# Will this change to a Trainium2 kernel pass its check?

The kernel runs 3 model parts in a row (f5, fnetb, gmlpl) on the 8 cores of one Trainium2 chip. It is written with Tile and Bass and kept as a source tree under src/, which a build step joins into one file. The check builds it, runs it in the instruction-level simulator with the race detector on, and compares the outputs with a reference. The source before the change passes.

## The change

~~~diff
--- a/src/f5/config.py
+++ b/src/f5/config.py
@@ -37,8 +37,8 @@
     ("xT", 12288, "f5_mod", "f5_att"),
     ("wqkv", 6144, "start", "f5_qkv"), ("wqkv_m", 6144, "f5_front", "f5_att"), ("bqkv", 768, "start", "f5_qkv"),
     ("c_row", 1024, "f5_qkv", "f5_qkv"), ("c_col", 32, "f5_qkv", "f5_qkv"), ("c_v", 256, "f5_qkv", "f5_att"),
-    ("cs", 768, "start", "f5_mod"), ("csT", 1536, "f5_mod", "f5_mod"), ("rope", 768, "f5_mod", "f5_qkv"),
-    ("rope_f", 1536, "start", "f5_mod"), ("cosT", 1536, "f5_mod", "f5_qkv"), ("sinT", 1536, "f5_mod", "f5_qkv"),
+    ("cs", 768, "start", "f5_front"), ("csT", 1536, "f5_front", "f5_front"), ("rope", 768, "f5_front", "f5_qkv"),
+    ("rope_f", 1536, "start", "f5_front"), ("cosT", 1536, "f5_front", "f5_qkv"), ("sinT", 1536, "f5_front", "f5_qkv"),
     ("q_b", 1536, "f5_qkv", "f5_qkv"), ("k_b", 1536, "f5_qkv", "f5_qkv"),
     ("rope_c0", 768, "f5_qkv", "f5_qkv"), ("rope_c1", 768, "f5_qkv", "f5_qkv"),
     ("rope_s0", 768, "f5_qkv", "f5_qkv"), ("rope_s1", 768, "f5_qkv", "f5_qkv"),
--- a/src/f5/front.py
+++ b/src/f5/front.py
@@ -1,7 +1,7 @@
 from src.common import norms
 from src.common.env import ACT, ALU, BF, F32
 from src.f5 import config as C
-BY_ACT = (5,)
+BY_ACT = (3,)
 def statistics(env, x, i):
     nc = env.nc
     st = env.sb(f"x_st{i % 2}", [128, 2, 6], F32)
--- a/src/f5/layer.py
+++ b/src/f5/layer.py
@@ -12,9 +12,10 @@
         env.stream.lag = n
     return setter
 LOADS = [
-    ("start", "mod", modulation.load), *C.X.entries("f5_x")[:1], ("start", "rope", rope.load),
-    *C.WMOD.entries("f5_w_mod"), ("x1", "lag", lag(4)), *C.X.entries("f5_x")[1:], ("x1", "qkv", qkv.load), ("x1", "lag", lag(None)),
-    *C.WO.entries("f5_w_o"), *C.WUP.entries("f5_w_up"), ("f5_front", "own", rows), *C.WDOWN.entries("f5_w_down"),
+    ("start", "rope", rope.load), ("start", "mod", modulation.load), *C.X.entries("f5_x")[:1], *C.WMOD.entries("f5_w_mod"),
+    *C.X.entries("f5_x")[1:], ("x1", "qkv", qkv.load),
+    ("f5_mod", "lag", lag(2)), *C.WO.entries("f5_w_o"), ("f5_mod", "lag", lag(None)),
+    *C.WUP.entries("f5_w_up"), ("f5_front", "own", rows), *C.WDOWN.entries("f5_w_down"),
 ]
 def head(env, ex):
     w = env.w
@@ -22,22 +23,23 @@
     stage = front.run(env, w["x"])
     next(stage)
     sc = modulation.silu(env, w["mod"][0])
-    tables = rope.tables(env, *w["rope"])
     next(stage)
     heads = qkv.open_heads(env)
     rows = modulation.compute(env, ex, sc, w["wmod"], w["mod"][1])
     env.enter("f5_front")
     next(stage)
+    tables = rope.tables(env, *w["rope"])
     next(stage)
-    warm(env, 2)
+    next(stage)
     env.enter("f5_qkv")
     cols, scale = modulation.columns(env, rows)
-    wm, col, row_v = qkv.modulate(env, *w["qkv"], cols)
-    for _ in range(3):
+    wm, m0 = qkv.scale_rows(env, w["qkv"][0], cols)
+    for _ in range(2):
+        warm(env, 2)
         next(stage)
-        warm(env, 2)
+    warm(env, 2)
     xT = run_to_end(stage)
-    qkv.run(env, xT, wm, col, *tables, heads)
+    row_v = qkv.run(env, xT, wm, *w["qkv"], m0, *tables, heads)
     both = modulation.halves(env, rows)
     more = [lambda lo=lo: qkv.values(env, xT, wm, row_v, heads[2], lo, lo + 2, 6 + lo // 2 % 2) for lo in (0, 2, 4)]
     more.pop(0)()
--- a/src/f5/qkv.py
+++ b/src/f5/qkv.py
@@ -5,8 +5,8 @@
     env.stream.load(w, [(w[:, :, 128 * i:128 * i + 128], env.ins[f"f5_w_{name}"].rearrange("(k p) n -> p k n", p=128)) for i, name in enumerate("qkv")])
     env.stream.load(b, [(b[0:1, 128 * i:128 * i + 128], env.ins[f"f5_b_{name}"].rearrange("(a n) -> a n", a=1)) for i, name in enumerate("qkv")], env.nc.scalar)
     return w, b
-def modulate(env, w, b, cols):
-    nc, k = env.nc, env.consts
+def scale_rows(env, w, cols):
+    nc = env.nc
     g1 = env.sb("mod1", [128, 8], F32)
     nc.vector.tensor_scalar(g1[:], cols[:, 8:16], 1.0, None, ALU.add)
     m0 = env.sb("mod0", [128, 8])
@@ -17,6 +17,9 @@
             nc.scalar.activation(wm[:, i, :], w[:, i, :], ACT.Copy, scale=g1[:, i:i + 1])
         else:
             nc.vector.tensor_scalar(wm[:, i, :], w[:, i, :], g1[:, i:i + 1], None, ALU.mult)
+    return wm, m0
+def constants(env, w, b, m0):
+    nc, k = env.nc, env.consts
     ps = env.ps("c_ps", 0)
     for i in range(9):
         left, right = (k.ones[0:1, 0:1], b[0:1, :]) if i == 0 else (m0[:, i - 1:i], w[:, i - 1, :])
@@ -30,13 +33,16 @@
         nc.tensor.matmul(ps[:, i:i + 1], row[0:1, 128 * i:128 * i + 128], k.ones_f[0:1, 0:1], start=True, stop=True)
     col = env.sb("c_col", [128, 2], F32)
     nc.scalar.copy(col[:], ps[:, 0:2])
-    return wm, col, row_v
-def project(env, i, u, xT, wm, col, out):
+    return col, row_v
+def project(env, i, u, xT, wm):
     nc, at = env.nc, 384 * u
     ps = env.ps("qk_ps", 2 + (2 * i + u) % 2)
     for k in range(8):
         nc.tensor.matmul(ps[:, 0:384], wm[:, k, 128 * i:128 * i + 128], xT[:, k, at:at + 384], start=k == 0, stop=k == 7)
-    nc.scalar.activation(out[:, at:at + 384], ps[:, 0:384], ACT.Identity, bias=col[:, i:i + 1])
+    return ps
+def take(env, i, u, ps, col, out):
+    at = 384 * u
+    env.nc.scalar.activation(out[:, at:at + 384], ps[:, 0:384], ACT.Identity, bias=col[:, i:i + 1])
 def rotate(env, u, b, cosT, sinT, rot, heads, bank):
     nc, at = env.nc, 384 * u
     ps = env.ps("rot_ps", bank)
@@ -66,14 +72,17 @@
             nc.scalar.copy(k[h][64:128, lo:hi], env.consts.zeros[64:128, 0:hi - lo])
             nc.scalar.copy(k[h][64:65, lo:hi], env.consts.ones[64:65, 0:hi - lo])
     return q, k, v
-def run(env, xT, wm, col, cosT, sinT, rot, heads):
-    b = [env.sb(f"{name}_b", [128, C.T]) for name in "qk"]
-    project(env, 0, 0, xT, wm, col, b[0])
-    project(env, 0, 1, xT, wm, col, b[0])
-    rotate(env, 0, b[0], cosT, sinT, rot, heads[0], 4)
-    project(env, 1, 0, xT, wm, col, b[1])
-    rotate(env, 1, b[0], cosT, sinT, rot, heads[0], 5)
-    project(env, 1, 1, xT, wm, col, b[1])
-    rotate(env, 0, b[1], cosT, sinT, rot, heads[1], 4)
-    rotate(env, 1, b[1], cosT, sinT, rot, heads[1], 5)
+def run(env, xT, wm, w, b, m0, cosT, sinT, rot, heads):
+    out = [env.sb(f"{name}_b", [128, C.T]) for name in "qk"]
+    first = [project(env, 0, u, xT, wm) for u in range(2)]
+    col, row_v = constants(env, w, b, m0)
+    for u in range(2):
+        take(env, 0, u, first[u], col, out[0])
+    for u in range(2):
+        ps = project(env, 1, u, xT, wm)
+        rotate(env, u, out[0], cosT, sinT, rot, heads[0], 4 + u)
+        take(env, 1, u, ps, col, out[1])
+    for u in range(2):
+        rotate(env, u, out[1], cosT, sinT, rot, heads[1], 4 + u)
+    return row_v
 
--- a/src/f5/rope.py
+++ b/src/f5/rope.py
@@ -9,11 +9,11 @@
     for e in range(128):
         m[(e % 64) // 2, 128 + e] = 1.0
         m[32 + (e % 64) // 2, 256 + e] = 1.0
+    cs = env.sb("cs", [128, 6, 64])
+    env.stream.load(cs, [(cs[:, :, 32 * i:32 * i + 32], env.ins[name].rearrange("(i p) c -> p i c", p=128))
+                         for i, name in enumerate(("f5_cos", "f5_sin"))], nc.scalar)
     full = env.fp("rope_f", [128, 384])
     env.stream.load(full, [(full[:], nc.inline_tensor(m, name="rope_picks")[:, :])], nc.gpsimd)
-    cs = env.sb("cs", [128, 6, 64])
-    env.stream.load(cs, [(cs[:, :, 32 * i:32 * i + 32], env.ins[name].rearrange("(i p) c -> p i c", p=128))
-                         for i, name in enumerate(("f5_cos", "f5_sin"))], nc.gpsimd)
     return full, cs
 def tables(env, full, cs):
     nc = env.nc
~~~

## Review

The diff moves the loads of rope and mod, the call of rope.tables and the life ranges of cs, csT, rope and cosT. Which lines of src/ define or use the stream's lag, load, enter and those tile names?

~~~text
$ grep -rnE '\.lag|def load|def enter|"csT?"|"rope_f"|"rope"|"cosT"|"sinT"|rope\.|c_ps|qk_ps|rot_ps|def ps|def sb|def fp' src
src/gmlpl/tables.py:13:def load_token_weights(env):
src/common/stream.py:13:        self.n, self.gate, self.sent, self.lag = 0, None, [], None
src/common/stream.py:14:    def load(self, tile, pieces, engine=None, run=None):
src/common/stream.py:21:        behind = self.sent[-self.lag] if self.lag and engine is None else None
src/common/stream.py:57:    def load(self, env, src, stage=None, engine=None):
src/common/env.py:10:    def enter(self, stage):
src/common/env.py:14:    def sb(self, name, shape, dtype=BF):
src/common/env.py:16:    def fp(self, name, shape):
src/common/env.py:18:    def ps(self, name, bank, shape=(128, 512), dtype=F32):
src/fnetb/tables.py:5:def load_token_rows(env):
src/build.py:158:def load(name):
src/f5/config.py:40:    ("cs", 768, "start", "f5_mod"), ("csT", 1536, "f5_mod", "f5_mod"), ("rope", 768, "f5_mod", "f5_qkv"),
src/f5/config.py:41:    ("rope_f", 1536, "start", "f5_mod"), ("cosT", 1536, "f5_mod", "f5_qkv"), ("sinT", 1536, "f5_mod", "f5_qkv"),
src/f5/layer.py:12:        env.stream.lag = n
src/f5/layer.py:15:    ("start", "mod", modulation.load), *C.X.entries("f5_x")[:1], ("start", "rope", rope.load),
src/f5/layer.py:25:    tables = rope.tables(env, *w["rope"])
src/f5/rope.py:4:def load(env):
src/f5/rope.py:12:    full = env.fp("rope_f", [128, 384])
src/f5/rope.py:14:    cs = env.sb("cs", [128, 6, 64])
src/f5/rope.py:20:    rope = env.sb("rope", [128, 384])
src/f5/rope.py:25:    csT = env.sb("csT", [64, C.T])
src/f5/rope.py:28:    for i, name in enumerate(("cosT", "sinT")):
src/f5/block.py:6:def load_rows(env, group):
src/f5/qkv.py:3:def load(env):
src/f5/qkv.py:20:    ps = env.ps("c_ps", 0)
src/f5/qkv.py:28:    ps = env.ps("c_ps2", 1)
src/f5/qkv.py:36:    ps = env.ps("qk_ps", 2 + (2 * i + u) % 2)
src/f5/qkv.py:42:    ps = env.ps("rot_ps", bank)
src/f5/modulation.py:3:def load(env):
~~~

The stream's load is at src/common/stream.py line 14, and line 21 makes a load wait for self.sent[-self.lag] when lag is set and engine is None; the diff changes lag from 4 to 2 in another place. What does load add to sent, and what does it wait for?

~~~text
$ cat -n src/common/stream.py | sed -n '1,75p'
1	from concourse import mybir
2	RING = 24
3	RUN = 1024
4	BIAS_ROWS = {
5	    "bup0": (0, 0, 3072), "bout": (0, 3072, 1024), "bup": (32, 0, 2048), "bo": (32, 2048, 1024), "bdown": (32, 3072, 1024),
6	    "bdown0": (64, 0, 768), "b1up": (64, 768, 384), "b1down": (64, 1152, 768), "bside": (64, 1920, 384), "bgate": (64, 2304, 384),
7	}
8	BIAS_BYTES = 8192
9	class Stream:
10	    def __init__(self, env):
11	        self.env = env
12	        self.sems = [env.tc.alloc_semaphore(f"stream{i}") for i in range(RING)]
13	        self.n, self.gate, self.sent, self.lag = 0, None, [], None
14	    def load(self, tile, pieces, engine=None, run=None):
15	        if engine is self.env.nc.gpsimd:
16	            for dst, src in pieces:
17	                engine.dma_start(dst, src)
18	            return
19	        sem, gate, self.gate = self.sems[self.n % RING], self.gate, None
20	        total = 16 * len(pieces) + sum(n for s, n, _ in self.sent if s is sem)
21	        behind = self.sent[-self.lag] if self.lag and engine is None else None
22	        self.sent.append((sem, 16 * len(pieces), total))
23	        self.n += 1
24	        with self.env.tc.tile_critical(name=f"load{self.n}", done={(sem, 16 * len(pieces)): [tile[:]]}) as section:
25	            if gate is not None:
26	                info = mybir.DependencyInfo(mybir.DependencyClass.Sync, mybir.DependencyReason.DATA)
27	                self.env.tc.add_manual_dep(section, gate.ins.name, info, reason="the exchange has the DMA engines first")
28	            if behind is not None:
29	                self.env.nc.sync.wait_ge(behind[0], behind[2])
30	            for dst, src in pieces:
31	                (engine or self.env.nc.sync).dma_start(dst, src, max_dma_last_dim=run).then_inc(sem, 16)
32	    def hold(self, ins):
33	        self.gate = ins
34	    def row(self, name, src):
35	        line, at, width = BIAS_ROWS[name]
36	        view = self.env.bias_rows[line:line + 1, at:at + width]
37	        self.env.nc.sync.dma_start(view, src.rearrange("(a n) -> a n", a=1))
38	        return Row(view, self.env.consts.ones[line:line + 1, :])
39	class Row:
40	    def __init__(self, view, ones):
41	        self.view, self._ones = view, ones
42	    def __call__(self, col, width):
43	        return self.view[:, col:col + width]
44	    def ones(self, n):
45	        return self._ones[:, 0:n]
46	class Blocks:
47	    def __init__(self, name, n_k, width, step, first, last):
48	        self.name, self.n_k, self.width, self.step, self.last = name, n_k, width, step, last
49	        n = n_k // step
50	        self.first = [first] * n if isinstance(first, str) else first
51	        self.tiles = [None] * n
52	    def plan(self):
53	        return [(f"{self.name}.{i}", 2 * self.step * self.width, first, self.last) for i, first in enumerate(self.first)]
54	    def entries(self, key, engine=None):
55	        stages = list(dict.fromkeys(self.first))
56	        return [(stage, self.name, lambda env, stage=stage: self.load(env, env.ins[key], stage, engine)) for stage in stages]
57	    def load(self, env, src, stage=None, engine=None):
58	        for i, first in enumerate(self.first):
59	            if stage in (None, first):
60	                lo, tile = 128 * self.step * i, env.sb(f"{self.name}.{i}", [128, self.step, self.width])
61	                rows = src[lo:lo + 128 * self.step, :].rearrange("(k p) n -> p k n", p=128)
62	                run = None
63	                if self.step == 1 and self.width > RUN:
64	                    tile_view, rows = tile[:, 0, :], rows[:, 0, :]
65	                    run = max(r for r in (512, 768, 1024) if self.width % r == 0)
66	                env.stream.load(tile, [(tile[:] if run is None else tile_view, rows)], engine and getattr(env.nc, engine), run)
67	                self.tiles[i] = tile
68	        return self
69	    def __call__(self, k, col, width):
70	        return self.tiles[k // self.step][:, k % self.step, col:col + width]
71	def packed_row(env, name, key, groups, width):
72	    t = env.sb(name, [128, width])
73	    env.stream.load(t, [(t[:], env.ins[key].rearrange("(g a n) -> g a n", g=groups, a=1).to_broadcast([groups, 128 // groups, width]))])
74	    return t
~~~

Line 25 of src/f5/layer.py calls rope.tables, which the diff moves behind a front stage, and the earlier lines named csT at src/f5/rope.py line 25. Which engines and PSUM banks do the rope tables use, and on which queues are cs and rope_f loaded?

~~~text
$ cat -n src/f5/rope.py | sed -n '1,40p'
1	import numpy as np
2	from src.common.env import BF
3	from src.f5 import config as C
4	def load(env):
5	    nc = env.nc
6	    m = np.zeros((128, 384), np.float32)
7	    for i in range(64):
8	        m[2 * i + 1, 2 * i], m[2 * i, 2 * i + 1] = -1.0, 1.0
9	    for e in range(128):
10	        m[(e % 64) // 2, 128 + e] = 1.0
11	        m[32 + (e % 64) // 2, 256 + e] = 1.0
12	    full = env.fp("rope_f", [128, 384])
13	    env.stream.load(full, [(full[:], nc.inline_tensor(m, name="rope_picks")[:, :])], nc.gpsimd)
14	    cs = env.sb("cs", [128, 6, 64])
15	    env.stream.load(cs, [(cs[:, :, 32 * i:32 * i + 32], env.ins[name].rearrange("(i p) c -> p i c", p=128))
16	                         for i, name in enumerate(("f5_cos", "f5_sin"))], nc.gpsimd)
17	    return full, cs
18	def tables(env, full, cs):
19	    nc = env.nc
20	    rope = env.sb("rope", [128, 384])
21	    nc.gpsimd.tensor_copy(rope[:], full[:])
22	    ps = env.ps("cs_t", 4, (64, 6, 128), BF)
23	    for i in range(6):
24	        nc.tensor.transpose(ps[:, i, :], cs[:, i, :], env.consts.ident[:])
25	    csT = env.sb("csT", [64, C.T])
26	    nc.scalar.copy(csT[:], ps[:].rearrange("p a b -> p (a b)"))
27	    out = []
28	    for i, name in enumerate(("cosT", "sinT")):
29	        full = env.sb(name, [128, C.T])
30	        for u in range(2):
31	            ps = env.ps(f"{name}_{u}", 4 + 2 * i + u)
32	            nc.tensor.matmul(ps[:, 0:384], rope[0:64, 128 + 128 * i:256 + 128 * i], csT[:, 384 * u:384 * u + 384], start=True, stop=True)
33	            nc.scalar.copy(full[:, 384 * u:384 * u + 384], ps[:, 0:384])
34	        out.append(full)
35	    return out[0], out[1], rope[:, 0:128]
~~~

The diff sets BY_ACT in src/f5/front.py to (3,) and adds and moves next(stage) lines in src/f5/layer.py. How many yields does front.run have, and which PSUM banks and tiles does it touch between them?

~~~text
$ cat -n src/f5/front.py | sed -n '1,60p'
1	from src.common import norms
2	from src.common.env import ACT, ALU, BF, F32
3	from src.f5 import config as C
4	BY_ACT = (5,)
5	def statistics(env, x, i):
6	    nc = env.nc
7	    st = env.sb(f"x_st{i % 2}", [128, 2, 6], F32)
8	    for u in range(2):
9	        nc.vector.bn_stats(st[:, u, :], x(i, 512 * u, 512))
10	    mv = env.sb(f"x_mv{i % 2}", [128, 2], F32)
11	    nc.vector.bn_aggr(mv[:], st[:].rearrange("p a b -> p (a b)"))
12	    norms.rstd(env, mv[:, 1:2], mv[:, 1:2], C.EPS)
13	    return mv
14	def statistics_by_act(env, x, i):
15	    nc = env.nc
16	    junk, sums = env.sb(f"xhat{i % 2}", [128, C.D]), env.fp(f"x_sum{i % 2}", [128, 2])
17	    mv = env.sb(f"x_mv{i % 2}", [128, 2], F32)
18	    nc.scalar.activation(junk[:], x(i, 0, C.D), ACT.Identity, accum_out=sums[:, 0:1])
19	    nc.vector.tensor_scalar(mv[:, 0:1], sums[:, 0:1], 1.0 / C.D, None, ALU.mult)
20	    nc.vector.tensor_scalar(sums[:, 0:1], sums[:, 0:1], -1.0 / C.D, None, ALU.mult)
21	    nc.scalar.activation(junk[:], x(i, 0, C.D), ACT.Square, bias=sums[:, 0:1], accum_out=sums[:, 1:2])
22	    nc.vector.tensor_scalar(mv[:, 1:2], sums[:, 1:2], 1.0 / C.D, None, ALU.mult)
23	    norms.rstd(env, mv[:, 1:2], mv[:, 1:2], C.EPS)
24	    return mv
25	def turn(env, x, i, mv, xT):
26	    nc = env.nc
27	    xhat = env.sb(f"xhat{i % 2}", [128, C.D])
28	    nc.vector.tensor_scalar(xhat[:], x(i, 0, C.D), mv[:, 0:1], mv[:, 1:2], ALU.subtract, ALU.mult)
29	    ps = env.ps("x_t", 2 + i % 2, (128, 8, 128), BF)
30	    for j in range(8):
31	        nc.tensor.transpose(ps[:, j, :], xhat[:, 128 * j:128 * j + 128], env.consts.ident[:])
32	    nc.scalar.copy(xT[:, :, 128 * i:128 * i + 128], ps[:])
33	def run(env, x):
34	    xT = env.sb("xT", [128, 8, C.T])
35	    mv = statistics(env, x, 0)
36	    yield
37	    for i in range(6):
38	        ahead = None
39	        if i < 5:
40	            ahead = (statistics_by_act if i + 1 in BY_ACT else statistics)(env, x, i + 1)
41	        turn(env, x, i, mv, xT)
42	        mv = ahead
43	        yield
44	    return xT
~~~

front.run yields once after the first statistics and once per row group for six groups; BY_ACT (3,) puts statistics_by_act, with x_sum1 and xhat1, at i = 2, before f5_qkv is entered. The stream uses a ring of 24 semaphores. Which life stages and byte sizes does src/f5/config.py give x_sum1, cs, csT, rope and their neighbours?

~~~text
$ cat -n src/f5/config.py | sed -n '1,75p'
1	from src.common import ffn, norms
2	from src.common.cores import EIGHT
3	from src.common.env import BF, F32
4	from src.common.stream import Blocks
5	T, D, HID, HEADS, DH = 768, 1024, 2048, 2, 64
6	EPS = 1e-6
7	SHARDS = {
8	    "f5_w_mod": (None, EIGHT), "f5_b_mod": (EIGHT,),
9	    "f5_w_q": (None, EIGHT), "f5_w_k": (None, EIGHT), "f5_w_v": (None, EIGHT),
10	    "f5_b_q": (EIGHT,), "f5_b_k": (EIGHT,), "f5_b_v": (EIGHT,),
11	}
12	class Group:
13	    def __init__(self, name, first, n_sets):
14	        self.name, self.first, self.n_sets = name, first, n_sets
15	        self.slots = 2 * n_sets
16	        self.rows = 32 * n_sets
17	        self.G = 128 // self.rows
18	        self.W = D // self.G
19	LATE, EARLY = Group("late", 1, 2), Group("early", 0, 1)
20	WMOD = Blocks("wmod", 8, 768, 2, "x0", "f5_mod")
21	X = Blocks("x", 6, D, 1, ["start", "start", "x1", "x1", "x1", "x1"], "f5_qkv")
22	WO = Blocks("wo", 8, D, 4, "f5_mod", "f5_out")
23	WUP = Blocks("wup", 8, HID, 1, "f5_mod", "f5_early")
24	WDOWN = Blocks("wdown", 16, D, 4, "f5_front", "f5_early")
25	WEIGHTS = [WMOD, X, WO, WUP, WDOWN]
26	BUFFERS = {"mod_rows": ([16, 384], F32), "got_late": ([128, 4, 128], BF), "got_early": ([128, 2, 128], BF),
27	           "y_late_all": ([128, 4, 768], BF)}
28	REST_BUFFERS = {"y_early_all": ([128, 2, 1024], BF), "y_late_end": ([128, 4, 256], BF)}
29	PLAN = [
30	    ("condr", 256, "start", "f5_mod"), ("cond_t", 512, "start", "f5_mod"),
31	    ("cond_s", 512, "start", "f5_mod"), ("cond_c", 32, "start", "f5_mod"), ("bmod", 1536, "start", "f5_mod"),
32	    ("mod_mine", 1536, "start", "f5_mod"), ("mod_rows", 1536, "start", "f5_qkv"), ("mod_cols", 192, "f5_qkv", "f5_ffn"),
33	    ("mod_scale", 32, "f5_qkv", "f5_ffn"), ("mod_hl", 768, "f5_qkv", "f5_att"), ("mod_pick", 32, "f5_qkv", "f5_att"),
34	    ("mod1", 32, "f5_qkv", "f5_qkv"), ("mod0", 32, "f5_qkv", "f5_qkv"),
35	    ("xhat0", 2048, "f5_mod", "f5_qkv"), ("xhat1", 2048, "f5_mod", "f5_qkv"), ("x_st0", 64, "f5_mod", "f5_qkv"),
36	    ("x_st1", 64, "f5_mod", "f5_qkv"), ("x_mv0", 32, "f5_mod", "f5_qkv"), ("x_sum0", 32, "f5_mod", "f5_qkv"), ("x_sum1", 32, "f5_mod", "f5_qkv"), ("x_mv1", 32, "f5_mod", "f5_qkv"),
37	    ("xT", 12288, "f5_mod", "f5_att"),
38	    ("wqkv", 6144, "start", "f5_qkv"), ("wqkv_m", 6144, "f5_front", "f5_att"), ("bqkv", 768, "start", "f5_qkv"),
39	    ("c_row", 1024, "f5_qkv", "f5_qkv"), ("c_col", 32, "f5_qkv", "f5_qkv"), ("c_v", 256, "f5_qkv", "f5_att"),
40	    ("cs", 768, "start", "f5_mod"), ("csT", 1536, "f5_mod", "f5_mod"), ("rope", 768, "f5_mod", "f5_qkv"),
41	    ("rope_f", 1536, "start", "f5_mod"), ("cosT", 1536, "f5_mod", "f5_qkv"), ("sinT", 1536, "f5_mod", "f5_qkv"),
42	    ("q_b", 1536, "f5_qkv", "f5_qkv"), ("k_b", 1536, "f5_qkv", "f5_qkv"),
43	    ("rope_c0", 768, "f5_qkv", "f5_qkv"), ("rope_c1", 768, "f5_qkv", "f5_qkv"),
44	    ("rope_s0", 768, "f5_qkv", "f5_qkv"), ("rope_s1", 768, "f5_qkv", "f5_qkv"),
45	    ("q_a0", 1536, "f5_mod", "f5_att"), ("q_a1", 1536, "f5_mod", "f5_att"),
46	    ("k_a0", 1536, "f5_mod", "f5_att"), ("k_a1", 1536, "f5_mod", "f5_att"),
47	    ("v_a", 1568, "f5_mod", "f5_att"), ("neg_m", 32, "f5_att", "f5_att"),
48	    ("p0", 9216, "f5_att", "f5_att"), ("p1", 9216, "f5_att", "f5_att"), ("rec", 64, "f5_att", "f5_att"),
49	    ("y_late_all", 6144, "start", "fn1_mix"), ("y_late_end", 2048, "fn1_mix", "gm_in"), ("y_early_all", 4096, "fn1_mix", "gm_in"),
50	]
51	for _g, _b in ((LATE, "f5_ffn"), (EARLY, "f5_early")):
52	    _n, _w = _g.name, _g.W
53	    PLAN += [(f"gate_a_{_n}", 4 * _w, "f5_att", _b), (f"gate_f_{_n}", 4 * _w, "f5_att", _b), (f"x_{_n}", 2 * _w, "f5_front", _b),
54	             (f"mix_{_n}", 256 * _g.slots, "f5_att", "f5_out"), (f"got_{_n}", 256 * _g.slots, "start", "f5_out"),
55	             (f"mixT_{_n}", 16 * _g.rows, "f5_out", "f5_out"), (f"tmp_{_n}", 4 * _w, "f5_out", _b),
56	             (f"x1_{_n}", 4 * _w, "f5_out", _b), (f"h_{_n}", 2 * _w, "f5_out", _b), (f"hT_{_n}", 2 * _w, "f5_out", _b),
57	             (f"y_{_n}", 2 * _w, "f5_ffn", "gm_in")]
58	    PLAN += norms.plan(f"ln_{_n}", _g.G, "f5_out", _b) + ffn.plan(_n, 2 * _w, "f5_out", _b)
59	for _w in WEIGHTS:
60	    PLAN += _w.plan()
~~~

Lines 35 and 36 of src/f5/config.py keep xhat1 and x_sum1 from f5_mod to f5_qkv, so the act statistics at i = 2 fall inside their lives; csT, cs and rope_f now live through f5_front. Where in src/ is the stage order set, are LOADS run, and is the plan placed?

~~~text
$ grep -rnE 'LOADS|STAGES|PLAN\b|\.plan\(\)|\.enter\(|"x0"|SBUF|place\(|bank_of|\.lag\b|\.hold\(|warm' src
src/gmlpl/config.py:13:PLAN = [
src/gmlpl/config.py:25:    PLAN += _w.plan()
src/gmlpl/layer.py:2:from src.common.warm import warm
src/gmlpl/layer.py:4:LOADS = [
src/gmlpl/layer.py:14:    env.enter("gm_in")
src/gmlpl/layer.py:20:    env.enter("gm_mix")
src/gmlpl/layer.py:21:    warm(env, 4)
src/gmlpl/enter.py:2:from src.common.warm import warm
src/gmlpl/enter.py:15:    warm(env, 2)
src/gmlpl/spatial.py:2:from src.common.warm import warm
src/gmlpl/spatial.py:25:    warm(env, 8, 7)
src/schedule.py:6:from src.common.warm import warm
src/schedule.py:10:STAGES = ["start", "x0", "x1", "f5_mod", "f5_front", "f5_qkv", "f5_att", "f5_out", "f5_norm", "f5_ffn", "f5_early",
src/schedule.py:14:    plan = consts.PLAN + f5_config.PLAN + fnetb_config.PLAN + gmlpl_config.PLAN
src/schedule.py:16:        env = Env(tc, ins, outs, Arena(sbuf, psum, plan, STAGES, LIMIT))
src/schedule.py:18:        env.loads = f5.LOADS + [("f5_norm", "late consts", lambda env: env.consts.late(env))] + fnetb.LOADS + gmlpl.LOADS
src/schedule.py:22:                for stage in ("start", "x0", "x1"):
src/schedule.py:23:                    env.enter(stage)
src/schedule.py:26:                warm(env, 4)
src/schedule.py:28:                warm(env, 24)
src/schedule.py:33:    env.enter("fn1_ffn")
src/schedule.py:37:    warm(env, 18)
src/schedule.py:46:    warm(env, 10)
src/schedule.py:52:    warm(env, 6)
src/schedule.py:56:    warm(env, 8)
src/common/warm.py:2:def warm(env, n, bank=BANK, size=512):
src/common/warm.py:4:        ps, zeros = env.ps("warm", bank), env.consts.zeros
src/common/stream.py:13:        self.n, self.gate, self.sent, self.lag = 0, None, [], None
src/common/stream.py:21:        behind = self.sent[-self.lag] if self.lag and engine is None else None
src/common/consts.py:6:PLAN = [
src/common/norms.py:2:from src.common.warm import warm
src/common/norms.py:3:def stats(env, src, groups, tag, ps_bank, keep_warm=0):
src/common/norms.py:11:    warm(env, keep_warm)
src/fnetb/mixing.py:2:from src.common.warm import warm
src/fnetb/mixing.py:14:    env.stream.hold(landed)
src/fnetb/mixing.py:16:        env.enter(stage)
src/fnetb/mixing.py:21:    warm(env, 3)
src/fnetb/ffn_first.py:2:from src.common.warm import warm
src/fnetb/ffn_first.py:9:    warm(env, 2, 3)
src/fnetb/config.py:18:PLAN = [
(79 lines in all)
~~~

The grep did not print the placement, but it shows the stage list at src/schedule.py line 10, the Arena at line 16 and the stages start, x0 and x1 entered at lines 22 and 23. In which order do the stages run there, and what is around the call of the first layer and the exchange?

~~~text
$ cat -n src/schedule.py | sed -n '1,60p'
1	from src.common import consts
2	from src.common.arena import Arena
3	from src.common.env import Env
4	from src.common.exchange import round_of
5	from src.common.stream import Stream
6	from src.common.warm import warm
7	from src.f5 import config as f5_config, layer as f5
8	from src.fnetb import config as fnetb_config, layer as fnetb
9	from src.gmlpl import config as gmlpl_config, layer as gmlpl, tables as gmlpl_tables
10	STAGES = ["start", "x0", "x1", "f5_mod", "f5_front", "f5_qkv", "f5_att", "f5_out", "f5_norm", "f5_ffn", "f5_early",
11	          "fn0_mix", "fn0_ffn", "fn1_mix", "fn1_ffn", "fn1_early", "gm_in", "gm_mix", "gm_out", "end"]
12	LIMIT = 212800
13	def run(tc, ins, outs):
14	    plan = consts.PLAN + f5_config.PLAN + fnetb_config.PLAN + gmlpl_config.PLAN
15	    with tc.sbuf_pool(name="sbuf", bufs=1) as sbuf, tc.psum_pool(name="psum", bufs=1) as psum:
16	        env = Env(tc, ins, outs, Arena(sbuf, psum, plan, STAGES, LIMIT))
17	        env.stream = Stream(env)
18	        env.loads = f5.LOADS + [("f5_norm", "late consts", lambda env: env.consts.late(env))] + fnetb.LOADS + gmlpl.LOADS
19	        with tc.manual_schedule():
20	            with round_of(env, {**f5_config.BUFFERS, **fnetb_config.FIRST_BUFFERS}) as ex:
21	                env.consts = consts.Consts(env)
22	                for stage in ("start", "x0", "x1"):
23	                    env.enter(stage)
24	                every, late, early = f5.run(env, ex)
25	                y0 = every
26	                warm(env, 4)
27	                every, own = fnetb.first(env, ex, every, late, lambda: f5.store_late(env, y0))
28	                warm(env, 24)
29	            with round_of(env, {**f5_config.REST_BUFFERS, **fnetb_config.LAST_BUFFERS, **gmlpl_config.BUFFERS}) as ex:
30	                rows = fnetb.second_mixing(env, every, own)
31	                tail(env, ex, rows, late, early)
32	def tail(env, ex, x1, late, early):
33	    env.enter("fn1_ffn")
34	    hot, cold = fnetb.last(env, ex, 1, x1, (0, 1, 2, 3, 4)), fnetb.last(env, ex, 0, x1, (5, 6, 0, 1, 5))
35	    next(hot)
36	    next(cold)
37	    warm(env, 18)
38	    next(hot)
39	    next(hot)
40	    env.w["pos"] = gmlpl_tables.token_weights(env, *env.w["gm_pos"])
41	    next(cold)
42	    y1 = next(hot)
43	    gm = gmlpl.run(env, ex, y1)
44	    next(gm)
45	    next(cold)
46	    warm(env, 10)
47	    f5.send_rest(ex, late, early)
48	    next(gm)
49	    next(hot, None)
50	    next(gm)
51	    f5.store_rest(env, ex)
52	    warm(env, 6)
53	    next(gm)
54	    next(cold)
55	    next(cold, None)
56	    warm(env, 8)
57	    for g in (1, 0):
58	        fnetb.store_set(env, ex, g)
59	    next(gm, None)
~~~

src/schedule.py joins the LOADS part by part at line 18; then, under manual_schedule, it builds the constants before it enters start, x0 and x1. The open hazards are reuse of a ring semaphore now that cs takes a slot, PSUM banks 4 to 7 and SBUF placement. Which lines issue stream loads or allocate PSUM outside the files already read?

~~~text
$ grep -rnE 'stream\.load|packed_row\(|stream\.row|class Arena|def (enter|place|get|take|fit|compute|columns|halves|silu|load)\b|^BANK|env\.ps\("(mod|cond|c_|v_|hl|pick|cols)|RING|\.entries\(' src
src/gmlpl/tables.py:9:        out += [w.load(env, ins["gmlpl_w_in0"][:, cols]), env.stream.row(row, ins["gmlpl_b_in0"][cols])]
src/gmlpl/tables.py:12:    return C.WOUT.load(env, env.ins["gmlpl_w_out0"]), env.stream.row("bout", env.ins["gmlpl_b_out0"])
src/gmlpl/tables.py:15:    env.stream.load(w, [(w[:], env.ins["gmlpl_w_pos0"].rearrange("(p q) s -> p q s", q=2))])
src/gmlpl/tables.py:17:    env.stream.load(b, [(b[:], env.ins["gmlpl_b_pos0"].rearrange("(p q) a -> a q p", q=2))])
src/gmlpl/tables.py:31:    g_in = packed_row(env, "g_in", "gmlpl_g_a0", 4, 256)
src/gmlpl/tables.py:32:    b_in = packed_row(env, "b_in", "gmlpl_b_a0", 4, 256)
src/gmlpl/tables.py:33:    return g_in, b_in, packed_row(env, "g_s", "gmlpl_g_s0", 1, C.MINE), packed_row(env, "b_s", "gmlpl_b_s0", 1, C.MINE)
src/common/warm.py:1:BANK = 7
src/common/arena.py:4:BANK = 2048
src/common/arena.py:5:def fit(plan, stages, order):
src/common/arena.py:29:class Arena:
src/common/stream.py:2:RING = 24
src/common/stream.py:12:        self.sems = [env.tc.alloc_semaphore(f"stream{i}") for i in range(RING)]
src/common/stream.py:14:    def load(self, tile, pieces, engine=None, run=None):
src/common/stream.py:19:        sem, gate, self.gate = self.sems[self.n % RING], self.gate, None
src/common/stream.py:57:    def load(self, env, src, stage=None, engine=None):
src/common/stream.py:66:                env.stream.load(tile, [(tile[:] if run is None else tile_view, rows)], engine and getattr(env.nc, engine), run)
src/common/stream.py:71:def packed_row(env, name, key, groups, width):
src/common/stream.py:73:    env.stream.load(t, [(t[:], env.ins[key].rearrange("(g a n) -> g a n", g=groups, a=1).to_broadcast([groups, 128 // groups, width]))])
src/common/consts.py:27:        env.stream.load(full, [(full[:], nc.inline_tensor(picks(), name="picks")[:, :])], nc.scalar)
src/common/consts.py:47:        env.stream.load(full, [(full[:], env.nc.inline_tensor(m.reshape(128, 64), name="fold_picks")[:, :])])
src/common/env.py:10:    def enter(self, stage):
src/fnetb/layer.py:3:    return [env.stream.row(name, env.ins[key]) for name, key in pairs]
src/fnetb/layer.py:5:    *C.COS_D.entries("fnetb_cos_d"), *C.SIN_D.entries("fnetb_sin_d"), *C.WUP0.entries("fnetb_w_m0up"),
src/fnetb/layer.py:6:    *C.WDOWN0.entries("fnetb_w_m0down"), ("f5_norm", "ct_rows", tables.load_token_rows),
src/fnetb/layer.py:9:    *C.WUP1.entries("fnetb_w_m1up"), *C.WDOWN1.entries("fnetb_w_m1down"),
src/fnetb/tables.py:9:        env.stream.load(rows, own_rows(rows, env.ins[key], 0, 2, env.pid))
src/fnetb/tables.py:28:            out[kind + norm] = packed_row(env, f"{kind}_{norm}{sub}", f"fnetb_{kind}_{norm}{sub}", groups, width)
src/build.py:158:def load(name):
src/build.py:181:    def place(name):
src/f5/layer.py:8:        env.w[name] = env.stream.row(name, env.ins[key])
src/f5/layer.py:15:    ("start", "mod", modulation.load), *C.X.entries("f5_x")[:1], ("start", "rope", rope.load),
src/f5/layer.py:16:    *C.WMOD.entries("f5_w_mod"), ("x1", "lag", lag(4)), *C.X.entries("f5_x")[1:], ("x1", "qkv", qkv.load), ("x1", "lag", lag(None)),
src/f5/layer.py:17:    *C.WO.entries("f5_w_o"), *C.WUP.entries("f5_w_up"), ("f5_front", "own", rows), *C.WDOWN.entries("f5_w_down"),
src/f5/rope.py:4:def load(env):
src/f5/rope.py:13:    env.stream.load(full, [(full[:], nc.inline_tensor(m, name="rope_picks")[:, :])], nc.gpsimd)
src/f5/rope.py:15:    env.stream.load(cs, [(cs[:, :, 32 * i:32 * i + 32], env.ins[name].rearrange("(i p) c -> p i c", p=128))
src/f5/block.py:8:    env.stream.load(x, own_rows(x, env.ins["f5_x"], group.first, group.n_sets, env.pid, group.G))
src/f5/qkv.py:3:def load(env):
src/f5/qkv.py:5:    env.stream.load(w, [(w[:, :, 128 * i:128 * i + 128], env.ins[f"f5_w_{name}"].rearrange("(k p) n -> p k n", p=128)) for i, name in enumerate("qkv")])
(54 lines in all)
~~~

The printed part of the list did not show modulation.py or its PSUM banks; it showed src/common/consts.py line 27 as a scalar stream load made before cs. How many ring slots does modulation.load take and on which queues, and which banks do compute, columns and halves hold around the moved rope.tables?

~~~text
$ cat -n src/f5/modulation.py | sed -n '1,75p'
1	from src.common.env import ACT, ALU, F32
2	from src.f5 import config as C
3	def load(env):
4	    nc = env.nc
5	    cond = env.sb("condr", [8, 128])
6	    env.stream.load(cond, [(cond[:], env.ins["f5_cond"].rearrange("a (k p) -> (a k) p", p=128))], nc.scalar)
7	    b = env.sb("bmod", [1, 768])
8	    env.stream.load(b, [(b[:], env.ins["f5_b_mod"].rearrange("(a n) -> a n", a=1))], nc.scalar)
9	    return cond, b
10	def silu(env, cond):
11	    nc = env.nc
12	    t = env.sb("cond_t", [8, 128], F32)
13	    nc.scalar.activation(t[:], cond[:], ACT.Tanh, scale=0.5)
14	    s = env.sb("cond_s", [8, 128], F32)
15	    nc.vector.scalar_tensor_tensor(s[:], t[:], 1.0, cond[:], ALU.add, ALU.mult)
16	    turned = env.ps("mod_t", 0, (128, 8))
17	    nc.tensor.transpose(turned[:], s[:], env.consts.ident_f[0:8, 0:8])
18	    sc = env.sb("cond_c", [128, 8])
19	    nc.vector.tensor_scalar(sc[:], turned[:], 0.5, None, ALU.mult)
20	    return sc
21	def compute(env, ex, sc, w, b):
22	    nc, k = env.nc, env.consts
23	    ps = env.ps("mod_ps", 1)
24	    for i in range(9):
25	        for j in range(2):
26	            if i == 0:
27	                left, right = k.ones[0:1, 0:64], b[0:1, 384 * j:384 * j + 384]
28	            else:
29	                left, right = sc[:, i - 1:i].to_broadcast([128, 64]), w(i - 1, 384 * j, 384)
30	            nc.tensor.matmul(ps[64 * j:64 * j + 64, 0:384], left, right, start=i == 0, stop=i == 8)
31	    mine = env.sb("mod_mine", [128, 384], F32)
32	    nc.scalar.copy(mine[:], ps[:, 0:384])
33	    return ex.gather("mod_rows", mine[0:128:64, :], "R j c -> S (R j) c")
34	def columns(env, rows):
35	    nc = env.nc
36	    ps = env.ps("mod_c", 0, (128, 3, 16))
37	    for b in range(3):
38	        nc.tensor.transpose(ps[:, b, :], rows[:, 128 * b:128 * b + 128], env.consts.ident_f[0:16, 0:16])
39	    cols = env.sb("mod_cols", [128, 48], F32)
40	    nc.vector.tensor_copy(cols[:].rearrange("p (r b) -> p b r", b=3), ps[:])
41	    scale = env.sb("mod_scale", [128, 8], F32)
42	    nc.vector.tensor_scalar(scale[:], cols[:, 32:40], 1.0, None, ALU.add)
43	    return cols, scale
44	def halves(env, rows):
45	    nc = env.nc
46	    t = env.sb("mod_hl", [48, 384])
47	    nc.gpsimd.memset(t[:], 0.0)
48	    nc.gpsimd.tensor_copy(t[0:16, :], rows[:])
49	    nc.gpsimd.tensor_tensor(t[32:48, :], rows[:], t[0:16, :], ALU.subtract)
50	    pick = env.sb("mod_pick", [48, 16])
51	    nc.gpsimd.tensor_tensor(pick[:], env.consts.ident[0:48, 0:16], env.consts.ident[0:48, 32:48], ALU.add)
52	    return t, pick
53	def spread(env, both, group, which, name, bank):
54	    nc, n, w = env.nc, group.rows, group.W
55	    rows, pick = both
56	    ps = env.ps(f"{name}_ps_{group.name}", bank)
57	    for g in range(group.G):
58	        start = 1024 * which + w * g
59	        at = start
60	        while at < start + w:
61	            r, c = divmod(at, 384)
62	            size = min(384 - c, start + w - at)
63	            nc.tensor.matmul(ps[g * n:g * n + n, at - start:at - start + size], pick[:, r:r + 1].to_broadcast([48, n]), rows[:, c:c + size], start=True, stop=True)
64	            at += size
65	    out = env.sb(f"{name}_{group.name}", [128, w], F32)
66	    nc.scalar.copy(out[:], ps[:, 0:w])
67	    return out
~~~

modulation.load takes two slots, both on scalar; with cs ahead of condr, cs is the second stream load after picks and wup.7 the 26th, so both use slot 1 of the 24. Which lines of docs decide when two increments of one semaphore are a race, and whether one DMA queue completes in order?

~~~text
$ grep -rnE '[Ss]emaphore race|SemaphoreRace|semaphore_race|sem_race|[Ff][Ii][Ff][Oo]|same queue|in order' docs
(library or docs, not printed)
~~~

docs/trainium-docs/engines/05-dma-engines.md lines 131, 425 and 427 bear on queue order; line 425 says of descriptors that share both an SDMA engine and a queue on it that the completion of a later one promises the finished reads, not the finished writes, of an earlier one. That leaves cs and wup.7 on slot 1 open. Which lines of lib/concourse state how the detector or tile_critical treats increments of one semaphore by two loads?

~~~text
$ grep -rnE '[Ss]emaphore.{0,12}[Rr]ace|[Ss]em_?[Rr]ace|[Rr]ace.{0,40}[Ss]em|done: |done=|concurrent.{0,30}(inc|sem)|unordered|happens.before|def tile_critical' lib/concourse
(library or docs, not printed)
~~~

The grep in lib/concourse pointed to race_detector.pyi line 42, where SemaphoreRace is declared, and tile_rust.pyi line 849; it did not state the treatment of two loads on one semaphore. What does race_detector.pyi say about increments on one semaphore?

~~~text
$ cat -n lib/concourse/race_detector.pyi | sed -n '1,80p'
(library or docs, not printed)
~~~

The declarations read in race_detector.pyi name SemaphoreRace without its rule, so they did not settle slot 1, shared by cs and wup.7. The stages, stage yields and PSUM banks that were read agree with the change. Exact arena placement was not read and stays open. Does the check accept the changed kernel?

## Verdict

1. The change puts rope.tables in f5_front, loads cs on scalar through the stream, moves the lag to WO, splits qkv.modulate and moves ACT statistics to group 3.
2. Lives: config lines 40-41 ended cs, csT and rope_f at f5_mod; the diff extends them to f5_front, where tables runs. Lines 35-36 keep xhat1 and x_sum1 from f5_mod to f5_qkv, covering group 3. The arena's placement was not read, so fit is open; overflow is unlikely.
3. Stages: front.py lines 36 and 43 yield seven times; the new head takes five, then two, before run_to_end.
4. PSUM: first projections hold banks 2 and 3, constants use 0 and 1 (qkv.py lines 20, 28, 36). Each bank 2 or 3 is taken by ACT before its next projection. rope.py uses 4 to 7 and copies them out before qkv.
5. Lag: wo.0 waits for wqkv and wo.1 for bqkv (stream.py lines 21, 28-29). Both are issued earlier without a lag, so no cycle appears.
6. Weightiest risk: picks is load 1, cs 2, and wup.7 is 2+2+2+4+4+2+2+8 = 26, so with RING 24 it shares slot 1 with cs. The PE reads cs later in program order than wup.7 is issued. The bqkv wait puts wup.7 behind a later scalar load, but docs line 425 does not promise finished writes. This is open; likely cs lands and is read long before wup.7 increments. It likely passes.

Forecast: passes.

## The check

~~~text
tile_stack_f5_fnetb_gmlpl.py: 34 modules, 1310 lines
Relative error of output 0 in the simulator: 2.515e-03
Relative error of output 1 in the simulator: 4.561e-03
Relative error of output 2 in the simulator: 6.000e-03
1 passed
~~~

## What the pass rests on

The changed kernel passed with small errors on three outputs, so slot 1, shared by cs and wup.7, raised no race; the pass does not show why. The lag makes wo.1 wait for bqkv, a scalar load issued after picks and cs. Does the check still pass when the lag around WO is taken away?

In src/f5/layer.py lag(2) makes wo.0 wait for wqkv and wo.1 for bqkv on sync. bqkv is issued on scalar after picks and cs, so this wait likely puts wup.6 and wup.7, loads 25 and 26, behind the completion of the loads that first used slots 0 and 1. Without it the increments on a shared slot have no order that was read, and the check should likely report a semaphore race on slot 0 or 1.

~~~diff
--- a/src/f5/layer.py
+++ b/src/f5/layer.py
@@ -14,7 +14,7 @@
 LOADS = [
     ("start", "rope", rope.load), ("start", "mod", modulation.load), *C.X.entries("f5_x")[:1], *C.WMOD.entries("f5_w_mod"),
     *C.X.entries("f5_x")[1:], ("x1", "qkv", qkv.load),
-    ("f5_mod", "lag", lag(2)), *C.WO.entries("f5_w_o"), ("f5_mod", "lag", lag(None)),
+    *C.WO.entries("f5_w_o"),
     *C.WUP.entries("f5_w_up"), ("f5_front", "own", rows), *C.WDOWN.entries("f5_w_down"),
 ]
 def head(env, ex):
~~~

Likely a semaphore race between a scalar load, picks or cs, and wup.6 or wup.7 on the same ring slot. A pass would mean that something other than this lag orders the slot.

~~~text
tile_stack_f5_fnetb_gmlpl.py: 34 modules, 1310 lines
Relative error of output 0 in the simulator: 2.515e-03
Relative error of output 1 in the simulator: 4.561e-03
Relative error of output 2 in the simulator: 6.000e-03
1 passed
~~~

The kernel passes without the lag, so the lag is not what keeps ring slots 0 and 1 safe in this run. The life ranges extended in src/f5/config.py lines 40 and 41 are the next candidate. How does src/common/arena.py place tiles, and does it check that a tile is used inside its range?

~~~text
$ cat -n src/common/arena.py | sed -n '1,80p'
1	import random
2	from concourse import mybir
3	ALIGN = 32
4	BANK = 2048
5	def fit(plan, stages, order):
6	    placed, out = [], {}
7	    for i in order:
8	        name, size, first, last = plan[i]
9	        a, b = stages.index(first), stages.index(last)
10	        size, at = -(-size // ALIGN) * ALIGN, 0
11	        for lo, hi, x, y in sorted(placed):
12	            if x <= b and a <= y and lo < at + size and at < hi:
13	                at = hi
14	        placed.append((at, at + size, a, b))
15	        out[name] = at
16	    return out, max(hi for _, hi, _, _ in placed)
17	def solve(plan, stages, limit):
18	    assert len({e[0] for e in plan}) == len(plan), "two entries share a name"
19	    assert all(stages.index(a) <= stages.index(b) for _, _, a, b in plan), "an entry ends before it starts"
20	    for seed in range(200):
21	        rnd = random.Random(seed)
22	        weight = [e[1] * (1 + (0.5 * rnd.random() if seed else 0)) for e in plan]
23	        out, end = fit(plan, stages, sorted(range(len(plan)), key=lambda i: -weight[i]))
24	        if end <= limit:
25	            return out
26	    raise AssertionError(f"no fit within {limit}; bytes per stage: {peaks(plan, stages)}")
27	def peaks(plan, stages):
28	    return {s: sum(size for _, size, a, b in plan if stages.index(a) <= i <= stages.index(b)) for i, s in enumerate(stages)}
29	class Arena:
30	    def __init__(self, sbuf, psum, plan, stages, limit):
31	        self.sbuf, self.psum = sbuf, psum
32	        self.offsets = solve(plan, stages, limit)
33	        self.sizes = {name: size for name, size, _, _ in plan}
34	    def tile(self, name, shape, dtype):
35	        words = 1
36	        for n in shape[1:]:
37	            words *= n
38	        size = words * mybir.dt.size(dtype)
39	        assert size <= self.sizes[name], f"{name}: {size} bytes, {self.sizes[name]} planned"
40	        return self.sbuf.tile(shape, dtype, name=name, offset=self.offsets[name])
41	    def bank(self, name, first, shape=(128, 512), dtype=mybir.dt.float32):
42	        return self.psum.tile(list(shape), dtype, name=name, offset=first * BANK)
~~~

Arena.tile asserts sizes alone; lines 12 and 13 let two tiles share bytes when their planned stages do not meet, and nothing in lines 34 to 40 checks the stage of use. In src/common/env.py, where do enter and sb act on tiles when f5_front begins, and is an overwritten tile released first?

~~~text
$ cat -n src/common/env.py | sed -n '1,40p'
1	from concourse import mybir
2	BF, F32 = mybir.dt.bfloat16, mybir.dt.float32
3	ACT, ALU = mybir.ActivationFunctionType, mybir.AluOpType
4	class Env:
5	    def __init__(self, tc, ins, outs, arena):
6	        self.tc, self.nc, self.ins, self.outs, self.arena = tc, tc.nc, ins, outs, arena
7	        self.pid = tc.nc.partition_id()
8	        self.consts = self.stream = None
9	        self.loads, self.w = [], {}
10	    def enter(self, stage):
11	        for first, name, load in self.loads:
12	            if first == stage:
13	                self.w[name] = load(self)
14	    def sb(self, name, shape, dtype=BF):
15	        return self.arena.tile(name, shape, dtype)
16	    def fp(self, name, shape):
17	        return self.arena.tile(name, shape, F32)
18	    def ps(self, name, bank, shape=(128, 512), dtype=F32):
19	        return self.arena.bank(name, bank, shape, dtype)
~~~

enter only runs the loads of its stage, and sb allocates at the fixed offset with no release by name. So at f5_front wdown or a later tile may take the bytes of a tile planned to end at f5_mod. What do the library lines say of using a tile after another is allocated over its bytes?

~~~text
$ grep -rnE 'overlap.{0,60}(releas|offset|tile)|use.after.release|released tile|after (it|its tile) (is|was) released|implicit(ly)? releas|evict' lib/concourse/tile_rust.pyi
(nothing)
~~~

The grep printed no line, so those library lines did not show what follows when a tile is used after another takes its bytes. src/common/arena.py lines 12 and 13 make the planned stages decide sharing. Does the kernel fail when cs, csT and rope_f end at f5_mod again while rope.tables stays in f5_front?

The ranges in src/f5/config.py lines 40 and 41 keep cs, csT and rope_f apart from tiles loaded on entering f5_front, such as wdown. rope.tables reads cs and rope_f and fills csT after that entry. With the old end at f5_mod, src/common/arena.py line 12 allows shared bytes. Likely wdown then waits for a tile whose last reader stands later in the program, which may be a deadlock in Tile's scheduler.

~~~diff
--- a/src/f5/config.py
+++ b/src/f5/config.py
@@ -37,8 +37,8 @@
     ("xT", 12288, "f5_mod", "f5_att"),
     ("wqkv", 6144, "start", "f5_qkv"), ("wqkv_m", 6144, "f5_front", "f5_att"), ("bqkv", 768, "start", "f5_qkv"),
     ("c_row", 1024, "f5_qkv", "f5_qkv"), ("c_col", 32, "f5_qkv", "f5_qkv"), ("c_v", 256, "f5_qkv", "f5_att"),
-    ("cs", 768, "start", "f5_front"), ("csT", 1536, "f5_front", "f5_front"), ("rope", 768, "f5_front", "f5_qkv"),
-    ("rope_f", 1536, "start", "f5_front"), ("cosT", 1536, "f5_front", "f5_qkv"), ("sinT", 1536, "f5_front", "f5_qkv"),
+    ("cs", 768, "start", "f5_mod"), ("csT", 1536, "f5_mod", "f5_mod"), ("rope", 768, "f5_front", "f5_qkv"),
+    ("rope_f", 1536, "start", "f5_mod"), ("cosT", 1536, "f5_front", "f5_qkv"), ("sinT", 1536, "f5_front", "f5_qkv"),
     ("q_b", 1536, "f5_qkv", "f5_qkv"), ("k_b", 1536, "f5_qkv", "f5_qkv"),
     ("rope_c0", 768, "f5_qkv", "f5_qkv"), ("rope_c1", 768, "f5_qkv", "f5_qkv"),
     ("rope_s0", 768, "f5_qkv", "f5_qkv"), ("rope_s1", 768, "f5_qkv", "f5_qkv"),
~~~

Likely a failure: a deadlock over tile slots in Tile's scheduler at the build. A pass could mean that the placement happens not to share these bytes.

~~~text
tile_stack_f5_fnetb_gmlpl.py: 34 modules, 1310 lines
E   concourse.bass_interp.DeadlockException: Deadlock detected!
E   Tile csT_403 (needed by I-404, InstTensorCopy from src/f5/rope.py:26) is waiting for a slot of tag 'offset=58368 bytes=1536 bufs=1 align_bytes=32' of pool 'sbuf' (bufs=1); live tiles on the bytes of that tag's free slots: wdown.0_355.
E   If tiles on the same bytes must be live at the same time, give one of them other bytes, for example with offset= or a larger ring window.
Core 0 deadlocked waiting for tile slot csT_403 (space=SB, bytes=196608, tag=Some("offset=58368 bytes=1536 bufs=1 align_bytes=32_sbuf_95")) in I-404
(cores stuck: [0]; every core's waits and its program are in check.log)
1 failed
~~~

## Why

In the changed kernel, which passed, src/f5/config.py plans cs, csT and rope_f through f5_front, where rope.tables now runs; src/common/arena.py line 12 lets tiles share bytes only when their planned stages do not meet. With the three ending at f5_mod again, Tile's scheduler deadlocked at the build: csT waited for bytes at offset 58368 on which wdown.0 was live. That run reverted three ranges together and names csT as waiting, so cs and rope_f are not isolated.

The first try slipped in taking lag(2) as the likely guard of ring slots 0 and 1: the kernel passed without it; what orders them was not isolated.

In these runs the kernel held where csT's planned range covered the stage in which rope.tables ran, and failed where it ended a stage earlier.

Read before the verdict: src/common/stream.py:1-75, src/f5/rope.py:1-40, src/f5/front.py:1-60, src/f5/config.py:1-75, src/schedule.py:1-60, src/f5/modulation.py:1-75, lib/concourse/race_detector.pyi:1-80.
